# Will this change to a Trainium2 kernel pass its check?

The kernel runs 3 model parts in a row (nomic, lumina, bloom560) on the 8 cores of one Trainium2 chip. It is written with Tile and Bass and kept as a source tree under src/, which a build step joins into one file. The check builds it, runs it in the instruction-level simulator with the race detector on, and compares the outputs with a reference. The source before the change passes.

## The change

~~~diff
--- a/src/bloom/attend.py
+++ b/src/bloom/attend.py
@@ -76,7 +76,7 @@
     for h, to, other in ((0, lower, upper), (1, upper, lower)):
         moved = dve.do([done], nc.vector.tensor_copy, half[to, :], o[other, :, 2 * h + 1 - h])
     for h, rows in enumerate((lower, upper)):
-        k.free[1] = dve.do([moved], nc.vector.tensor_tensor, k.at("b_mix")[rows, :], o[rows, :, 2 * h + h], half[rows, :], ADD)
+        k.free[1] = k.t["b_mix"] = dve.do([moved], nc.vector.tensor_tensor, k.at("b_mix")[rows, :], o[rows, :, 2 * h + h], half[rows, :], ADD)
 def steps(k, scored):
     ready = first.x(k)
     yield
--- a/src/bloom/ffn.py
+++ b/src/bloom/ffn.py
@@ -47,7 +47,7 @@
 def down(k):
     yield from product(k, "b_down", 2, 0, lambda i: k.at("b_hid")[:, i, :], 4, KB, [k.t["b_hid"]])
     y, done = k.t["b_down"]
-    k.free[0] = k.dve.do([done], k.nc.vector.tensor_copy, k.at("b_part")[:].rearrange("p (b t) -> p b t", b=KB), y)
+    k.free[0] = k.t["b_part"] = k.dve.do([done], k.nc.vector.tensor_copy, k.at("b_part")[:].rearrange("p (b t) -> p b t", b=KB), y)
 def steps(k):
     yield from oproj(k)
     yield from hidden(k)
--- a/src/bloom/first.py
+++ b/src/bloom/first.py
@@ -2,7 +2,8 @@
 from src.common.names import ADD, MUL
 from src.lumina.mod import mod
 def part(k, o, n, products, ready):
-    return k.dve.do([ready], k.nc.vector.tensor_copy, k.at("b_part0")[:, o : o + n, :], products[:, :, 0, :])
+    k.t["b_part0"] = k.dve.do([ready], k.nc.vector.tensor_copy, k.at("b_part0")[:, o : o + n, :], products[:, :, 0, :])
+    return k.t["b_part0"]
 def x(k):
     nc, dve = k.nc, k.dve
     total = k.bank(0)[:, 0:128]
--- a/src/schedule.py
+++ b/src/schedule.py
@@ -94,7 +94,7 @@
         l_ffn.take(k)
         l_ffn.hidden(k, 0, once(1, lambda: k.stream.go(None, k.pe.now)))
         l_ffn.down(k, 0, iter(()))
-        k.section.finish(k.pool, [k.at("b_part0")], k.dve.now)
+        k.section.finish(k.pool, [k.at("b_part0")], k.t["b_part0"])
     ex.send("b_part0", k.at("b_part0")[:].rearrange("p b t -> p (b t)"))
     ex.send("sum0", l_ffn.part(k, 0))
     send_h(k, ex, 2)
@@ -138,7 +138,7 @@
         for _ in both(rows, drain):
             pass
         if sent:
-            k.section.finish(k.pool, [k.at(sent)], k.dve.now)
+            k.section.finish(k.pool, [k.at(sent)], k.t[sent])
 def pieces(q):
     t0, n = PARTS[q]
     for h in range(2):
~~~

## Review

The change replaces k.dve.now with the recorded mark of one write in k.section.finish, for b_part0, b_part and b_mix. Which code in src/schedule.py surrounds the two finish calls, and what values can sent take?

~~~text
$ cat -n src/schedule.py | sed -n '60,139p'
60	        setup.constants(k)
61	        cache.load_values(k)
62	        attention.run()
63	    ex.send_to_first("y0", k.at("n_y0")[:].rearrange("p h c -> p (h c)"), lambda: store_y0(k, ex))
64	    ex.next_group()
65	    ex.send("mixA", k.at("l_mixA")[:])
66	    ex.send("mixB", k.at("l_mixB")[:])
67	    with section(k, "lumina_oproj"):
68	        l_oproj.run(k)
69	    for q in range(len(PARTS)):
70	        with section(k, f"lumina_h{q}"):
71	            l_oproj.part(k, q)
72	        if q < 2:
73	            send_h(k, ex, q)
74	    ex.send("x16", k.at("b_x16")[:].rearrange("p b t -> p (b t)"))
75	    with section(k, "lumina_wait"):
76	        k.nc.scalar.preload_act_table_set(k.EXP_TANH)
77	        k.stream.open(BEHIND_OPROJ, k.pe.now)
78	        warm(k, 4, 24)
79	def send_h(k, ex, q):
80	    ex.send(f"h2_{q}", k.at(f"l_h{q}")[:].rearrange("p b j -> p (b j)"))
81	def after(n, side):
82	    for _ in range(n):
83	        yield
84	    yield from side
85	def once(n, call):
86	    for _ in range(n):
87	        yield
88	    call()
89	def both(*sides):
90	    while [side for side in sides if next(side, side) is not side]:
91	        yield
92	def lumina_ffn_and_bloom(k, ex):
93	    with section(k, "lumina_ffn0", k.act):
94	        l_ffn.take(k)
95	        l_ffn.hidden(k, 0, once(1, lambda: k.stream.go(None, k.pe.now)))
96	        l_ffn.down(k, 0, iter(()))
97	        k.section.finish(k.pool, [k.at("b_part0")], k.dve.now)
98	    ex.send("b_part0", k.at("b_part0")[:].rearrange("p b t -> p (b t)"))
99	    ex.send("sum0", l_ffn.part(k, 0))
100	    send_h(k, ex, 2)
101	    bloom = after(5, b_attend.steps(k, lambda scored: k.stream.open(BEHIND_SCORES, scored)))
102	    ffn_part(k, 1, bloom, after(7, l_ffn.rows(k, 0)))
103	    ex.send("sum1", l_ffn.part(k, 1))
104	    send_h(k, ex, 3)
105	    send_h(k, ex, 4)
106	    ex.next_group()
107	    ffn_part(k, 2, bloom, after(6, l_ffn.rows(k, 1)), behind=lambda: k.stream.open(BEHIND_H2, k.pe.now), drain=bloom, sent="b_mix")
108	    ex.send("b_mix", k.at("b_mix")[:])
109	    ex.send("sum2", l_ffn.part(k, 2))
110	    send_y1(k, ex, 0)
111	    send_y1(k, ex, 1)
112	    bloom = after(5, b_ffn.steps(k))
113	    ffn_part(k, 3, bloom, after(6, l_ffn.rows(k, 2)))
114	    ex.send("sum3", l_ffn.part(k, 3))
115	    send_y1(k, ex, 2)
116	    rows = after(3, l_ffn.rows(k, 3, (3, 4)))
117	    ffn_part(k, 4, both(bloom, rows), drain=bloom, sent="b_part")
118	    ex.send("sum4", l_ffn.part(k, 4))
119	    ex.send("b_parts", k.at("b_part")[:])
120	    with section(k, "lumina_rows3", k.act):
121	        for _ in rows:
122	            pass
123	    send_y1(k, ex, 3)
124	    with section(k, "lumina_rows4"):
125	        warm(k, 6, 4)
126	        l_ffn.last_rows(k, 4)
127	    send_y1(k, ex, 4)
128	    with section(k, "bloom_final"):
129	        final.run(k)
130	    k.nc.scalar.dma_start(k.outs[2][:, :], k.at("b_y2")[:])
131	def ffn_part(k, q, bloom, rows=iter(()), behind=None, drain=iter(()), sent=None):
132	    with section(k, f"lumina_ffn{q}", k.act):
133	        side = both(bloom, rows)
134	        l_ffn.hidden(k, q, side)
135	        if behind:
136	            behind()
137	        l_ffn.down(k, q, side)
138	        for _ in both(rows, drain):
139	            pass
~~~

The diff alone does not show what finish does with its last argument. Where in src/ are section and finish defined and used?

~~~text
$ grep -rnE 'section|def finish|\.finish\(' src
src/schedule.py:10:from src.common.section import section
src/schedule.py:21:    with section(k, "nomic_attention"):
src/schedule.py:35:    with section(k, "modulation"):
src/schedule.py:38:    with section(k, "nomic_tail", k.dve):
src/schedule.py:47:    with section(k, "nomic_rows"):
src/schedule.py:51:    with section(k, "bloom_keys"):
src/schedule.py:55:    with section(k, "lumina_attention", k.dve):
src/schedule.py:58:        k.section.finish(k.pool, [k.at(n) for n in ("l_zsA", "l_zsB", "l_w")], k.pe.now)
src/schedule.py:67:    with section(k, "lumina_oproj"):
src/schedule.py:70:        with section(k, f"lumina_h{q}"):
src/schedule.py:75:    with section(k, "lumina_wait"):
src/schedule.py:93:    with section(k, "lumina_ffn0", k.act):
src/schedule.py:97:        k.section.finish(k.pool, [k.at("b_part0")], k.dve.now)
src/schedule.py:120:    with section(k, "lumina_rows3", k.act):
src/schedule.py:124:    with section(k, "lumina_rows4"):
src/schedule.py:128:    with section(k, "bloom_final"):
src/schedule.py:132:    with section(k, f"lumina_ffn{q}", k.act):
src/schedule.py:141:            k.section.finish(k.pool, [k.at(sent)], k.dve.now)
src/common/section.py:13:    def finish(self, lane, tensors, *tickets):
src/common/section.py:17:def section(k, name, by=None):
src/common/section.py:18:    k.section, lane = s, by = Section(k), by or k.pool
src/common/core.py:11:        self.marks, self.section = {}, None
src/common/attn.py:70:        self.finish(self.items[i], mixed)
src/lumina/ffn.py:55:            k.section.finish(act, [k.arena.psum[2]], act.now)
src/lumina/ffn.py:58:    k.section.finish(k.pool, [k.at(f"l_part{q % 2}")], act.now)
src/lumina/attend.py:7:    finish = lambda item, mixed: k.section.finish(k.dve, [first], mixed) if item == before else None
src/lumina/z.py:19:        k.section.finish(k.pool, [k.at(name)], done)
~~~

The calls surrounding finish in src/schedule.py cover lines 97 and 141, with sent being b_mix or b_part; finish is defined at src/common/section.py line 13. How do finish and the end of a section wait and release tensors?

~~~text
$ cat -n src/common/section.py | sed -n '1,60p'
1	from contextlib import contextmanager
2	class Section:
3	    def __init__(self, k):
4	        self.k, self.done, self.listed, self.counts = k, {}, set(), {}
5	    def mark(self, lane, tensors):
6	        if lane.name not in self.k.marks:
7	            self.k.marks[lane.name] = self.k.tc.alloc_semaphore(f"mark_{lane.name}")
8	        sem = self.k.marks[lane.name]
9	        self.counts[sem] = self.counts.get(sem, 0) + 1
10	        lane.engine.nop().then_inc(sem, 1)
11	        self.done[sem, self.counts[sem]] = [t[:] for t in tensors]
12	        self.listed |= {t.name for t in tensors}
13	    def finish(self, lane, tensors, *tickets):
14	        lane.wait(*tickets)
15	        self.mark(lane, tensors)
16	@contextmanager
17	def section(k, name, by=None):
18	    k.section, lane = s, by = Section(k), by or k.pool
19	    with k.tc.tile_critical(name=name, done=s.done):
20	        yield
21	        lane.wait(k.pe.now, k.act.now, k.dve.now, k.pool.now)
22	        aps = (getattr(x, "bass_ap", None) for inst in k.nc.cur_bb.bb.instructions for x in (*inst.ins, *inst.outs))
23	        used = {ap.tensor.name for ap in aps if ap is not None} - s.listed
24	        s.mark(lane, [t for t in (*k.arena.tensors.values(), *k.arena.psum) if t.name in used])
~~~

Those lines did not yet show what now, do, at and free are. How does src/common/core.py define the marks and the lanes that finish receives?

~~~text
$ cat -n src/common/core.py | sed -n '1,80p'
1	from src.common import consts
2	from src.common.arena import Arena
3	from src.common.lanes import Lane
4	from src.common.plan import KEPT, ONCE, SLOTS
5	from src.common.stream import Stream
6	class Core:
7	    EXP_LN, EXP_TANH = "natural_log_exp_and_others", "exp_and_others"
8	    def __init__(self, tc, ins, outs, base, plan):
9	        nc = tc.nc
10	        self.tc, self.nc, self.ins, self.outs = tc, nc, ins, outs
11	        self.marks, self.section = {}, None
12	        self.pe, self.act, self.dve, self.pool, self.sp = (
13	            Lane(tc, e, n) for e, n in ((nc.tensor, "pe"), (nc.scalar, "act"), (nc.vector, "dve"), (nc.gpsimd, "pool"), (nc.sync, "sp"))
14	        )
15	        self.arena = Arena(nc, base, plan)
16	        self.at, self.bank, self.free = self.arena.at, self.arena.bank, self.arena.bank_free
17	        self.stream = Stream(self, SLOTS, KEPT, ONCE)
18	        self.t = {}
19	    @property
20	    def ident(self):
21	        return self.at("ident")[:]
22	    @property
23	    def ones(self):
24	        return self.at("ones")[:]
25	    @property
26	    def eps(self):
27	        return {e: self.at("eps")[:, i : i + 1] for i, e in enumerate((1e-5, 1e-6))}
28	    def vec(self, name):
29	        return consts.vec(self, name)
~~~

The diff shows the last writes of b_mix in src/bloom/attend.py, made in a loop over two row halves. What else in that file writes b_mix or stores in k.t under that name?

~~~text
$ cat -n src/bloom/attend.py | sed -n '1,80p'
1	from src.bloom import first
2	from src.bloom.norm import norm
3	from src.common.names import ADD, BF, EXP, MAX, MUL, X
4	def project(k):
5	    nc, pe, dve, act, hT = k.nc, k.pe, k.dve, k.act, k.t["b_hT"]
6	    wide = dve.do([hT], nc.vector.tensor_copy, k.at("b_hT2")[:], k.at("b_hT")[:].unsqueeze(3).to_broadcast([128, 8, 16, 2]))
7	    qk, wv = k.stream.take("b_qk"), k.stream.take("b_v")
8	    acc = k.bank(0)[:, 0:32].rearrange("p (n t) -> p n t", n=2)
9	    pe.wait(hT, k.free[0])
10	    for n in range(2):
11	        for b in range(8):
12	            inst = nc.tensor.matmul(acc[:, n, :], qk[:, b, n * 128 : n * 128 + 128], k.at("b_hT")[:, b, :], start=b == 0, stop=b == 7)
13	    done = pe.tick(inst)
14	    k.stream.release(qk, done)
15	    q = acc[:, 0, :]
16	    for h in range(2):
17	        rows = slice(64 * h, 64 * h + 64)
18	        dve.do([done, k.t["b_zero"]], nc.vector.tensor_scalar, k.at("b_qbd")[rows, h::34], q[rows, :], k.vec("bloom560_b_q")[rows, :], None, ADD)
19	    k.t["b_q"] = k.free[0] = dve.do([], nc.vector.tensor_scalar, k.at("b_kn")[:], acc[:, 1, :], k.vec("bloom560_b_k"), None, ADD)
20	    yield
21	    acc = k.bank(1)[0:32, 0:128]
22	    pe.do([k.free[1], k.t["b_small"], wide], nc.tensor.matmul, acc, k.ones[0:1, 0:32], k.at("b_bv")[:], start=True, stop=False)
23	    for b in range(8):
24	        inst = nc.tensor.matmul(acc, k.at("b_hT2")[:, b, :, :].rearrange("p t h -> p (t h)"), wv[:, b, :], start=False, stop=b == 7)
25	    done = pe.tick(inst)
26	    k.stream.release(wv, done)
27	    yield
28	    k.t["b_vn"] = k.free[1] = act.do([done], nc.scalar.copy, k.at("b_vn")[:], acc)
29	def softmax(k, scored):
30	    nc, pe, dve, act = k.nc, k.pe, k.dve, k.act
31	    s, sn = k.bank(2)[0:32, :], k.bank(0)[0:32, 0:1]
32	    pe.wait(k.t["b_q"], k.free[2], k.free[0])
33	    for b in range(16):
34	        lhsT = k.at("b_qbd")[:, 32 * b : 32 * b + 32]
35	        nc.tensor.matmul(s, lhsT, k.at("b_kT")[:, b, :, :], start=b == 0, stop=b == 15)
36	        inst = nc.tensor.matmul(sn, lhsT, k.at("b_kn")[:, b : b + 1], start=b == 0, stop=b == 15)
37	        if b in (5, 10):
38	            yield
39	    done = pe.tick(inst)
40	    scored(done)
41	    yield
42	    sc, pn = k.at("b_sc"), k.at("b_pn")
43	    dve.do([done, k.t["b_bias"]], nc.vector.scalar_tensor_tensor, sc[:, 0:512], s, 0.125, k.at("b_bias")[:], MUL, ADD)
44	    k.free[2] = k.free[0] = done = dve.do([], nc.vector.tensor_scalar, sc[:, 512:513], sn, 0.125, None, MUL)
45	    yield
46	    done = dve.do([done], nc.vector.tensor_reduce, k.at("b_negm")[:], sc[:], X, MAX, negate=True)
47	    done = act.do([done], nc.scalar.activation, sc[:], sc[:], EXP, bias=k.at("b_negm")[:], accum_out=k.at("b_sum")[:])
48	    yield
49	    yield
50	    done = dve.do([done], nc.vector.reciprocal, k.at("b_rec")[:], k.at("b_sum")[:])
51	    k.t["b_pn"] = dve.do([done], nc.vector.tensor_scalar, pn[:], sc[:], k.at("b_rec")[:], None, MUL)
52	    yield
53	def mix(k):
54	    nc, pe, dve, act = k.nc, k.pe, k.dve, k.act
55	    pn, pT = k.at("b_pn"), k.at("b_pT")
56	    tp = k.bank(0, BF)[:, 0:128].rearrange("p (j r) -> p j r", j=4)
57	    pe.wait(k.t["b_pn"], k.free[0])
58	    for j in range(4):
59	        inst = nc.tensor.transpose(tp[:, j, :], pn[:, 128 * j : 128 * j + 128], k.ident[0:32, 0:32])
60	    k.free[0] = turned = act.do([pe.tick(inst)], nc.scalar.copy, pT[:], tp)
61	    last = dve.do([k.t["b_pn"]], nc.vector.tensor_copy, k.at("b_last")[:], pn[:, 512:513])
62	    diag = dve.do([last], nc.vector.tensor_scalar, k.at("b_diag")[:], k.ident[0:32, 0:32], k.at("b_last")[:], None, MUL)
63	    yield
64	    o = k.bank(1)[:, 0:64].rearrange("p (b c) -> p b c", b=16)
65	    pe.do([diag, k.t["b_vn"], k.free[1]], nc.tensor.matmul, o[:, :, 0::3], k.at("b_vn")[:], k.at("b_diag")[:].rearrange("p (b h) -> p b h", h=2), start=True, stop=False, skip_group_check=True)
66	    pe.wait(turned, k.t["b_vv"])
67	    for b in range(16):
68	        for h in range(2):
69	            for j in (0, 2):
70	                values = k.at("b_vv")[:, b, h, j : j + 2, :].rearrange("p j e -> p (j e)")
71	                inst = nc.tensor.matmul(o[:, b, 2 * h : 2 * h + 2], values, pT[:, j : j + 2, 2 * b + h], start=False, stop=(b, h, j) == (15, 1, 2), skip_group_check=True)
72	        if b % 4 == 3 and b < 15:
73	            yield
74	    done, half = pe.tick(inst), k.at("b_half")
75	    lower, upper = slice(0, 64), slice(64, 128)
76	    for h, to, other in ((0, lower, upper), (1, upper, lower)):
77	        moved = dve.do([done], nc.vector.tensor_copy, half[to, :], o[other, :, 2 * h + 1 - h])
78	    for h, rows in enumerate((lower, upper)):
79	        k.free[1] = dve.do([moved], nc.vector.tensor_tensor, k.at("b_mix")[rows, :], o[rows, :, 2 * h + h], half[rows, :], ADD)
80	def steps(k, scored):
~~~

finish makes its lane wait for the tickets and then marks with a nop; the section end waits on pe, act, dve and pool and lists used tensors not yet listed. How do Lane.wait, do, tick and now in src/common/lanes.py count tickets and skip waits?

~~~text
$ cat -n src/common/lanes.py | sed -n '1,60p'
1	class Lane:
2	    def __init__(self, tc, engine, name):
3	        self.engine, self.name = engine, name
4	        self.sem, self.count, self.seen = tc.alloc_semaphore(name), 0, {}
5	    def tick(self, inst):
6	        inst.then_inc(self.sem, 1)
7	        self.count += 1
8	        return self, self.count
9	    def wait(self, *tickets):
10	        for ticket in tickets:
11	            source, count = ticket or (self, 0)
12	            if self.seen.get(source.name, 0) < count:
13	                self.engine.wait_ge(source.sem, count)
14	                self.seen[source.name] = count
15	    def do(self, tickets, call, *args, **kw):
16	        self.wait(*tickets)
17	        return self.tick(call(*args, **kw))
18	    @property
19	    def now(self):
20	        return self, self.count
21	class Load:
22	    def __init__(self, tc, name):
23	        self.sem, self.name, self.count = tc.alloc_semaphore(name), name, 0
24	    def tick(self, inst):
25	        inst.then_inc(self.sem, 16)
26	        self.count += 16
27	        return self, self.count
~~~

The grep for finish showed calls at lines 55 and 58 of src/lumina/ffn.py, the latter on k.pool. Which instructions there write b_part0 through part and which touch pool or dve around the finish calls?

~~~text
$ cat -n src/lumina/ffn.py | sed -n '1,80p'
1	from src.bloom import first
2	from src.common.names import ADD, BF, MUL, TANH
3	from src.lumina.config import FB, KB, PARTS
4	from src.lumina.mod import mod
5	def take(k):
6	    k.t["l_ffn"] = {name: [k.stream.take(f"l_{name}") for _ in range(3)] for name in ("gate", "up", "down")}
7	def weights(k, name, b, f):
8	    units = k.t["l_ffn"][name]
9	    return units[f // 4][:, b, f % 4 * 128 : f % 4 * 128 + 128] if name == "down" else units[b // 4][:, b % 4, f * 128 : f * 128 + 128]
10	def part(k, q):
11	    size = 8 * KB * PARTS[q][1]
12	    return k.at(f"l_part{q % 2}")[:, 0:size].rearrange("p (r c) -> p r c", r=8)
13	def hidden(k, q, side):
14	    nc, pe, act, dve = k.nc, k.pe, k.act, k.dve
15	    x, hid = k.at(f"l_h2_{q}")[:].rearrange("p r (b j) -> p b r j", b=KB), k.at(f"l_hid{q % 2}")
16	    act_free, w = k.t.get(f"l_hid_free{q % 2}"), 8 * PARTS[q][1]
17	    for f in range(FB):
18	        i = f % 2
19	        banks, done = (4 + i, 6 + i), []
20	        tanh, silu = k.at(f"l_tanh{i}")[:, 0:w], k.at(f"l_silu{i}")[:, 0:w]
21	        for bank, name in zip(banks, ("gate", "up")):
22	            ps = k.bank(bank)[:, 0:w]
23	            pe.wait(k.free[bank])
24	            for b in range(KB):
25	                inst = nc.tensor.matmul(ps, weights(k, name, b, f), x[:, b], start=b == 0, stop=b == KB - 1)
26	            done.append(pe.tick(inst))
27	            if bank == banks[0]:
28	                t = act.do([done[0], k.t.get(f"l_tanh{i}")], nc.scalar.activation, tanh, ps, TANH, scale=0.5)
29	                s = k.free[bank] = k.t[f"l_tanh{i}"] = dve.do([t], nc.vector.scalar_tensor_tensor, silu, tanh, 1.0, ps, ADD, MUL)
30	            if f < FB - 1 and (w > 128 or bank == banks[1]):
31	                next(side, None)
32	        if (q, f) == (len(PARTS) - 1, FB - 1):
33	            for unit in k.t["l_ffn"]["gate"] + k.t["l_ffn"]["up"]:
34	                k.stream.release(unit, done[1])
35	        k.free[banks[1]] = k.t["l_hid"] = dve.do([s, done[1], act_free], nc.vector.scalar_tensor_tensor, hid[:, f, 0:w], silu, 0.5, ps, MUL, MUL)
36	    next(side, None)
37	def down(k, q, side):
38	    nc, pe, act = k.nc, k.pe, k.act
39	    n = PARTS[q][1]
40	    w, hid = 8 * n, k.at(f"l_hid{q % 2}")
41	    per, out = 512 // w, part(k, q).rearrange("p r (o j) -> p o r j", o=KB)
42	    pe.wait(k.t["l_hid"])
43	    for o in range(0, KB, per):
44	        left = (KB - o) // per - 1
45	        bank = 7 - left % 4
46	        pe.wait(k.free[bank])
47	        for i in range(per):
48	            for b in range(FB):
49	                inst = nc.tensor.matmul(k.bank(bank)[:, w * i : w * i + w], weights(k, "down", b, o + i), hid[:, b, 0:w], start=b == 0, stop=b == FB - 1)
50	        done = pe.tick(inst)
51	        src = k.bank(bank)[:, 0 : w * per].rearrange("p (o r j) -> p o r j", o=per, r=8)
52	        taken = first.part(k, o, per, src, done) if q == 0 and o < 8 else None
53	        k.free[bank] = act.do([done, taken], nc.scalar.copy, out[:, o : o + per], src)
54	        if left == 2:
55	            k.section.finish(act, [k.arena.psum[2]], act.now)
56	        next(side, None)
57	    k.t[f"l_hid_free{q % 2}"] = done
58	    k.section.finish(k.pool, [k.at(f"l_part{q % 2}")], act.now)
59	def rows(k, q, banks=(3, 3)):
60	    nc, pe, act, dve = k.nc, k.pe, k.act, k.dve
61	    t0, n = PARTS[q]
62	    parts, s = k.at(f"l_sum{q}"), k.at("l_s")[:, :, 0 : KB * n]
63	    for i in range(4):
64	        dve.do([], nc.vector.tensor_tensor, s[:, i, :], parts[:, i, :], parts[:, i + 4, :], ADD)
65	        if i % 2:
66	            yield
67	    for i, m in ((0, 2), (1, 3), (0, 1)):
68	        done = dve.do([dve.now], nc.vector.tensor_tensor, s[:, i, :], s[:, i, :], s[:, m, :], ADD)
69	    yield
70	    ready = residual(k, q, slice(0, KB), s[:, 0, :], done)[1]
71	    for half in range(2):
72	        yield
73	        done, bank = turn(k, q, half, banks[half], ready), banks[half]
74	        lane, copy = (act, nc.scalar.copy) if half else (dve, nc.vector.tensor_copy)
75	        k.free[bank] = lane.do([done], copy, k.at(f"l_rows{q}")[:, 768 * half : 768 * half + 768], k.bank(bank, BF)[0:n, 0:768])
76	def last_rows(k, q):
77	    nc, pe, act, dve = k.nc, k.pe, k.act, k.dve
78	    n = PARTS[q][1]
79	    parts, w, sums, ready = k.at(f"l_sum{q}"), KB // 2 * n, [], []
80	    for half in range(2):
~~~

Tickets are cumulative counts per lane, and act waits for b_part0's write (src/lumina/ffn.py lines 52-53) before pool's mark at line 58. b_part is written at line 50 of src/bloom/ffn.py. What else do steps and product in that file do on dve or pool before and after that write?

~~~text
$ cat -n src/bloom/ffn.py | sed -n '1,60p'
1	from src.bloom.config import KB
2	from src.bloom.norm import norm
3	from src.common.linear import Weights, project
4	from src.common.names import ADD, MUL, TANH
5	def product(k, name, units, bank, rhs, nk, nb, ready):
6	    ps = k.bank(bank)[:, 0 : nb * 16].rearrange("p (b t) -> p b t", b=nb)
7	    k.pe.wait(k.free[bank], *ready)
8	    per = nb // units
9	    for u in range(units):
10	        w = Weights(k, name, 1, nk, per * 128)
11	        w.take()
12	        for i in range(per):
13	            inst = project(k, ps[:, u * per + i, :], w, i * 128, rhs, nk)
14	            if nk * (i + 1) == 16 and i + 1 < per:
15	                yield
16	        done = k.pe.tick(inst)
17	        w.release(done)
18	        if u % 2 and u + 1 < units:
19	            yield
20	    k.t[name] = ps, done
21	def oproj(k):
22	    nc, dve = k.nc, k.dve
23	    yield from product(k, "b_o", 4, 0, lambda i: k.at("b_every")[:, i, :], 8, KB, [])
24	    yield
25	    (y, done), x1 = k.t["b_o"], k.at("b_x1")
26	    k.free[0] = done = dve.do([done], nc.vector.tensor_tensor, x1[:], y, k.at("b_x")[:], ADD)
27	    done = dve.do([done], nc.vector.tensor_tensor, x1[:], x1[:], k.vec("bloom560_b_o").unsqueeze(2).to_broadcast([128, KB, 16]), ADD)
28	    cast = k.act.do([done], nc.scalar.copy, k.at("b_xb")[:], x1[:])
29	    yield
30	    yield from norm(k, x1, k.at("b_xb"), cast, "g_m", "b_m")
31	def hidden(k):
32	    nc, dve, act = k.nc, k.dve, k.act
33	    yield from product(k, "b_up", 2, 1, lambda i: k.at("b_hT")[:, i, :], 8, 4, [k.t["b_hT"]])
34	    yield
35	    u, done = k.t["b_up"]
36	    pre, cube, t = (k.at(n)[:] for n in ("b_pre", "b_cube", "b_tanh"))
37	    k.free[1] = done = dve.do([done], nc.vector.tensor_tensor, pre, u, k.vec("bloom560_b_up").unsqueeze(2).to_broadcast([128, 4, 16]), ADD)
38	    done = dve.do([done], nc.vector.tensor_tensor, cube, pre, pre, MUL)
39	    done = dve.do([done], nc.vector.tensor_scalar, cube, cube, 0.044715, 1.0, MUL, ADD)
40	    done = dve.do([done], nc.vector.tensor_tensor, cube, cube, pre, MUL)
41	    yield
42	    done = act.do([done], nc.scalar.activation, t, cube, TANH, scale=0.7978845608028654)
43	    yield
44	    done = dve.do([done], nc.vector.scalar_tensor_tensor, t, t, 1.0, pre, ADD, MUL)
45	    k.t["b_hid"] = dve.do([done], nc.vector.tensor_scalar, k.at("b_hid")[:], t, 0.5, None, MUL)
46	    yield
47	def down(k):
48	    yield from product(k, "b_down", 2, 0, lambda i: k.at("b_hid")[:, i, :], 4, KB, [k.t["b_hid"]])
49	    y, done = k.t["b_down"]
50	    k.free[0] = k.dve.do([done], k.nc.vector.tensor_copy, k.at("b_part")[:].rearrange("p (b t) -> p b t", b=KB), y)
51	def steps(k):
52	    yield from oproj(k)
53	    yield from hidden(k)
54	    yield from down(k)
~~~

product stores under its name argument and shown callers pass b_o, b_up and b_down. The finish waits for b_part0, b_mix and b_part are all on k.pool, so work on pool later in the section may have leaned on them. Which lines in src/ issue work on pool or gpsimd?

~~~text
$ grep -rnE 'pool|gpsimd' src
src/bloom/norm.py:14:    r = n.rstd_by_pool()
src/bloom/setup.py:9:    nc, pool, bias = k.nc, k.pool, k.at("b_bias")
src/bloom/setup.py:10:    k.t["b_dist"] = pool.do([pool.now], nc.gpsimd.iota, bias[:].rearrange("p (j n) -> p j n", j=4), [[-1, 4], [-4, 128]], base=S, channel_multiplier=0, allow_small_or_imprecise_dtypes=True)
src/bloom/setup.py:11:    k.t["b_zero"] = pool.do([pool.now], nc.gpsimd.memset, k.at("b_qbd")[:], 0.0)
src/schedule.py:58:        k.section.finish(k.pool, [k.at(n) for n in ("l_zsA", "l_zsB", "l_w")], k.pe.now)
src/schedule.py:97:        k.section.finish(k.pool, [k.at("b_part0")], k.dve.now)
src/schedule.py:141:            k.section.finish(k.pool, [k.at(sent)], k.dve.now)
src/common/norm.py:48:    def rstd_by_pool(self):
src/common/norm.py:51:        return k.pool.do([moved, k.pool.now], k.nc.gpsimd.tensor_tensor, self.r, self.ln, k.at("eps")[:, 2:3].to_broadcast([128, self.width]), POW)
src/common/section.py:18:    k.section, lane = s, by = Section(k), by or k.pool
src/common/section.py:21:        lane.wait(k.pe.now, k.act.now, k.dve.now, k.pool.now)
src/common/core.py:12:        self.pe, self.act, self.dve, self.pool, self.sp = (
src/common/core.py:13:            Lane(tc, e, n) for e, n in ((nc.tensor, "pe"), (nc.scalar, "act"), (nc.vector, "dve"), (nc.gpsimd, "pool"), (nc.sync, "sp"))
src/common/consts.py:14:    nc, pool = k.nc, k.pool
src/common/consts.py:16:    zero = pool.tick(nc.gpsimd.memset(ident, 0.0))
src/common/consts.py:17:    pool.tick(nc.gpsimd.memset(k.at("ones")[:], 1.0))
src/common/consts.py:19:        pool.tick(nc.gpsimd.memset(k.at("eps")[:, i : i + 1], eps))
src/common/consts.py:20:    pool.wait(zero)
src/common/consts.py:21:    k.t["const"] = pool.tick(nc.gpsimd.affine_select(out=ident, in_=ident, compare_op=mybir.AluOpType.not_equal, fill=1.0, base=0, pattern=[[-1, 128]], channel_multiplier=1))
src/common/consts.py:28:        k.t["cond" if lane is cond else "rows"] = lane.tick(k.nc.gpsimd.dma_start(k.at("rows")[first : first + n, :], src.rearrange("(n p) -> n p", p=128)))
src/common/heads.py:2:    nc, dve, pool = k.nc, k.dve, k.pool
src/common/heads.py:5:    pool.do([zeroed, pool.now], nc.gpsimd.memset, k.at("kT")[64:65, :, :], 1.0)
src/common/heads.py:6:    k.t["ones"] = pool.do([pool.now], nc.gpsimd.memset, k.at("v")[:, :, :, 64:65], 1.0)
src/common/heads.py:9:    k.t["zeroed"] = k.pool.do([k.pe.now, k.pool.now], k.nc.gpsimd.memset, k.at("qT")[64:65, :, :], 0.0)
src/nomic/oproj.py:35:        k.t["n_res"] = k.pool.do([*k.t["n_xb"].values(), k.pool.now], nc.gpsimd.tensor_scalar, x[:, b, :], norm.c[:, b, :], gain[:, b : b + 1], None, MUL)
src/lumina/fold.py:4:    pool, nc = k.pool, k.nc
src/lumina/fold.py:6:        pool.do([pool.now], nc.gpsimd.memset, k.at(name)[:], 0.0)
src/lumina/fold.py:8:        k.t["l_ones"] = pool.do([pool.now], nc.gpsimd.memset, k.at("l_ones")[row : row + 1, :], 1.0)
src/lumina/ffn.py:58:    k.section.finish(k.pool, [k.at(f"l_part{q % 2}")], act.now)
src/lumina/qkv.py:35:    nc, act, dve, pool, i = k.nc, k.act, k.dve, k.pool, t % 2
src/lumina/qkv.py:46:    k.t[f"l_rot{t}"] = k.t[f"l_rs_free{i}"] = pool.do(
src/lumina/qkv.py:47:        [done, scale, k.t.get(f"l_rot_free{t % LAG}"), pool.now], nc.gpsimd.tensor_tensor, rot[:], a[:], rs[:].unsqueeze(2).to_broadcast([128, 6, 64]), MUL)
src/lumina/z.py:19:        k.section.finish(k.pool, [k.at(name)], done)
~~~

pool does tensor work in rstd_by_pool, called from src/bloom/norm.py line 14, between finish waits. Which tensors does src/common/norm.py have pool read and write, and which tickets order them with dve?

~~~text
$ cat -n src/common/norm.py | sed -n '1,58p'
1	from src.common.names import ADD, EXP, IDENT, LN, MUL, POW, SQUARE
2	from src.common.warm import warm
3	class Norm:
4	    def __init__(self, k, x, c, sq, ln, r, nb, width, group, eps, banks):
5	        self.k, self.x, self.c, self.sq, self.ln, self.r = k, x, c, sq, ln, r
6	        self.nb, self.width, self.group, self.eps = nb, width, group, eps
7	        self.banks = banks
8	        self.sum, self.var = (k.bank(b)[:, 0:width] for b in banks)
9	    def add(self, b, xb, ticket):
10	        k = self.k
11	        k.pe.wait(ticket, k.free[self.banks[0]] if b == 0 else None)
12	        inst = k.nc.tensor.matmul(self.sum, k.ones, xb, start=b == 0, stop=b == self.nb - 1)
13	        self.summed = k.pe.tick(inst)
14	    def deviations(self, ready):
15	        k, n, g = self.k, self.nb * 128, self.group
16	        k.dve.wait(ready, self.summed)
17	        self.centered, self.squared = {}, {}
18	        for b in range(0, self.nb, g):
19	            mean = self.sum.unsqueeze(1).to_broadcast([128, g, self.width])
20	            self.centered[b] = k.dve.tick(k.nc.vector.scalar_tensor_tensor(self.c[:, b : b + g, :], mean, -1.0 / n, self.x[:, b : b + g, :], MUL, ADD))
21	            self.squared[b] = k.act.do([self.centered[b]], k.nc.scalar.activation, self.sq[:, b : b + g, :], self.c[:, b : b + g, :], SQUARE)
22	        k.free[self.banks[0]] = self.centered[b]
23	    def squares_of(self, b):
24	        k = self.k
25	        k.pe.wait(self.squared[b], k.free[self.banks[1]] if b == 0 else None)
26	        for i in range(b, b + self.group):
27	            inst = k.nc.tensor.matmul(self.var, k.ones, self.sq[:, i, :], start=i == 0, stop=i == self.nb - 1)
28	        self.squares = k.pe.tick(inst)
29	    def center(self, ready, fill=0):
30	        self.deviations(ready)
31	        if fill:
32	            warm(self.k, self.banks[1], fill)
33	        for b in range(0, self.nb, self.group):
34	            self.squares_of(b)
35	    def apply(self, ready, gain, bias, out):
36	        k, half, done = self.k, self.nb // 2, {}
37	        k.act.wait(self.summed)
38	        for b0 in (0, half):
39	            c = self.c[:, b0 : b0 + half, :]
40	            t = k.dve.do([ready], k.nc.vector.tensor_tensor, c, c, self.r.unsqueeze(1).to_broadcast([128, half, self.width]), MUL)
41	            for b in range(b0, b0 + half):
42	                scale, shift = gain[:, b : b + 1], bias[:, b : b + 1]
43	                if b == b0:
44	                    done[b] = k.act.do([t], k.nc.scalar.activation, out[:, b, :], self.c[:, b, :], IDENT, scale=scale, bias=shift)
45	                else:
46	                    done[b] = k.dve.do([t, self.summed], k.nc.vector.tensor_scalar, out[:, b, :], self.c[:, b, :], scale, shift, MUL, ADD)
47	        return done
48	    def rstd_by_pool(self):
49	        k = self.k
50	        moved = k.free[self.banks[1]] = k.dve.do([self.squares], k.nc.vector.tensor_scalar, self.ln, self.var, 1.0 / (self.nb * 128), self.eps, MUL, ADD)
51	        return k.pool.do([moved, k.pool.now], k.nc.gpsimd.tensor_tensor, self.r, self.ln, k.at("eps")[:, 2:3].to_broadcast([128, self.width]), POW)
52	    def rstd(self):
53	        k = self.k
54	        k.act.wait(self.squares)
55	        done = k.act.tick(k.nc.scalar.activation(self.ln, self.var, LN, scale=1.0 / (self.nb * 128), bias=k.eps[self.eps]))
56	        k.free[self.banks[1]] = done
57	        k.act.wait(done)
58	        return k.act.tick(k.nc.scalar.activation(self.r, self.ln, EXP, scale=-0.5))
~~~

rstd_by_pool has pool read self.ln only after moved, a dve ticket later than the earlier dve reads of self.r, which closes pool leaning on dve there. The section code passes a done mapping to tc.tile_critical, and the lines so far do not show how Tile uses it. What do the docs say a done entry must cover?

~~~text
$ grep -rnE 'done=|`done`|tile_critical' docs
(library or docs, not printed)
~~~

The docs grep pointed to 02-tile.md lines 118-160. What must a done count cover, and what may its waiters assume?

~~~text
$ cat -n docs/trainium-docs/programming-models/02-tile.md | sed -n '116,168p'
(library or docs, not printed)
~~~

02-tile.md says a listed value must be true for its tiles and that Tile adds the later waits; product's callers leave no key collision. The act mark at src/common/section.py lines 21-24 still covers the rest of the body. Does the check agree that the narrower waits order every access?

## Verdict

1. The change replaces dve.now with the ticket of the last write of b_part0, b_mix or b_part in pool's wait before the mark (src/schedule.py 97, 141; src/common/section.py 13-15).
2. Ticket too early: Lane.tick counts one DVE semaphore upward (src/common/lanes.py 5-14). The b_mix key ends on the second half of the loop (src/bloom/attend.py 78-79), b_part has one write (src/bloom/ffn.py 50), and b_part0 keeps its last piece. No later write of these appears in the generators read. Closed.
3. b_part0: down issues no other DVE work with an empty side, so the ticket equals dve.now; ACT also waits for it (src/lumina/ffn.py 52-53).
4. Missing ticket or key collision: line 138 of src/schedule.py drains bloom first; product stores b_o, b_up and b_down. Closed.
5. Other DVE work, such as l_rows at src/lumina/ffn.py 75: unlisted tensors keep the ACT mark after waits on all four lanes (src/common/section.py 21-24), and by 02-tile.md Tile has later code wait for it where that code hinges on what the body did with them.
6. Pool arithmetic: rstd_by_pool waits for moved, a later DVE ticket than earlier reads of self.r (src/common/norm.py 50-51). Closed.
7. Heaviest risk: pool leaning on the wider wait inside library internals that were not read; likely harmless. The kernel passes.

Forecast: passes.

## The check

~~~text
tile_stack_nomic_lumina_bloom560.py: 45 modules, 1804 lines
Relative error of output 0 in the simulator: 3.199e-03
Relative error of output 1 in the simulator: 3.838e-03
Relative error of output 2 in the simulator: 6.006e-03
1 passed
~~~

## What the pass rests on

The changed kernel passed. The b_part ticket is the candidate: its copy may precede the act work that pool awaits at src/lumina/ffn.py line 58. Which lanes do residual, turn and last_rows use in lines 76-107, and could act learn of the b_part copy there?

~~~text
$ cat -n src/lumina/ffn.py | sed -n '76,107p'
76	def last_rows(k, q):
77	    nc, pe, act, dve = k.nc, k.pe, k.act, k.dve
78	    n = PARTS[q][1]
79	    parts, w, sums, ready = k.at(f"l_sum{q}"), KB // 2 * n, [], []
80	    for half in range(2):
81	        total = k.bank(4 + half)[:, 0:w]
82	        pe.wait(k.free[4 + half])
83	        for r in range(8):
84	            inst = nc.tensor.matmul(total, k.ident, parts[:, r, w * half : w * half + w], start=r == 0, stop=r == 7)
85	        sums.append((total, pe.tick(inst)))
86	    for half, (total, done) in enumerate(sums):
87	        k.free[4 + half], done = residual(k, q, slice(6 * half, 6 * half + 6), total, done)
88	        ready.append(done)
89	    for half in range(2):
90	        done = turn(k, q, half, 6 + half, ready[half])
91	        lane, copy = (dve, nc.vector.tensor_copy) if half else (act, nc.scalar.copy)
92	        k.free[6 + half] = lane.do([done], copy, k.at(f"l_rows{q}")[:, 768 * half : 768 * half + 768], k.bank(6 + half, BF)[0:n, 0:768])
93	def residual(k, q, blocks, total, done):
94	    dve, nc, (t0, n), nb = k.dve, k.nc, PARTS[q], blocks.stop - blocks.start
95	    y, yT = (k.at(f"l_{name}{q % 2}")[:, blocks, 0:n] for name in ("y", "yT"))
96	    gate = mod(k, 5)[:, blocks].unsqueeze(2).to_broadcast([128, nb, n])
97	    read = dve.do([done, k.t.get(f"l_y{q % 2}")], nc.vector.tensor_tensor, y, total.rearrange("p (b j) -> p b j", b=nb), gate, MUL)
98	    k.t[f"l_y{q % 2}"] = dve.do([read, k.t.get(f"l_yT{q % 2}")], nc.vector.tensor_tensor, yT, y, k.at("l_res")[:, blocks, t0 : t0 + n], ADD)
99	    return read, k.t[f"l_y{q % 2}"]
100	def turn(k, q, half, bank, ready):
101	    n = PARTS[q][1]
102	    yT, ps = k.at(f"l_yT{q % 2}")[:, :, 0:n], k.bank(bank, BF)[0:n, 0:768]
103	    k.pe.wait(ready, k.free[bank])
104	    for i in range(6):
105	        inst = k.nc.tensor.transpose(ps[:, 128 * i : 128 * i + 128], yT[:, 6 * half + i, :], k.ident)
106	    k.t[f"l_yT{q % 2}"] = done = k.pe.tick(inst)
107	    return done
~~~

How many times the side generators advance before b_part is written depends on the block counts. Which values do D, FB and KB have in src/lumina/config.py, lines 1 to 21?

~~~text
$ cat -n src/lumina/config.py | sed -n '1,21p'
1	ALL8 = ("core_a", "core_b", "hbm")
2	SHARDS = {
3	    "lumina_w_mod": (None, ALL8),
4	    "lumina_b_mod": (ALL8,),
5	    "lumina_w_q": (None, ALL8),
6	    "lumina_w_k": (None, ALL8),
7	    "lumina_w_v": (None, ALL8),
8	    "lumina_w_gate": (None, ALL8),
9	    "lumina_w_up": (None, ALL8),
10	    "lumina_w_down": (ALL8,),
11	}
12	T, D, FF = 1024, 1536, 4096
13	KB = D // 128
14	FB = 4
15	HEADS = 3
16	QT = KT = 8
17	ITEMS = ((0, 0, 1), (0, 1, 4), (0, 4, 8), (1, 0, 4), (1, 4, 8), (2, 0, 4), (2, 4, 6), (2, 6, 8))
18	OWN = 128
19	PARTS = ((0, 16), (16, 32), (48, 32), (80, 32), (112, 16))
20	MOST = max(n for _, n in PARTS)
21	EPS = 1e-6
~~~

The yields of product in src/bloom/ffn.py depend on KB of bloom. Which values do D and KB have in src/bloom/config.py, lines 1 to 18?

~~~text
$ cat -n src/bloom/config.py | sed -n '1,18p'
1	ALL8 = ("core_a", "core_b", "hbm")
2	SHARDS = {
3	    "bloom560_w_q": (None, ALL8),
4	    "bloom560_w_k": (None, ALL8),
5	    "bloom560_w_v": (None, ALL8),
6	    "bloom560_b_q": (ALL8,),
7	    "bloom560_b_k": (ALL8,),
8	    "bloom560_b_v": (ALL8,),
9	    "bloom560_k_past": (None, ALL8),
10	    "bloom560_v_past": (None, ALL8),
11	    "bloom560_w_up": (None, ALL8),
12	    "bloom560_b_up": (ALL8,),
13	    "bloom560_w_down": (ALL8,),
14	    "bloom560_slope": (ALL8,),
15	}
16	B, D, FF, S = 16, 1024, 4096, 512
17	KB = D // 128
18	EPS = 1e-5
~~~

residual works on dve and turn on pe; with FB 4 and KB 12, ffn4 advances its side four times in hidden and three in down. The 20 steps of ffn3 and ffn4 reach b_part at the seventeenth (13 in ffn3), at line 36, after l_hid. Does the race detector notice if pool waits only for the matmul ticket?

The ticket of the b_part copy guards the read by the b_parts send: pool waits for it before the nop that marks b_part. The copy follows l_hid on dve, and the act copies in down that pool awaits at src/lumina/ffn.py line 58 depend on dve only up to l_hid or earlier. With the matmul ticket under the key, nothing seen orders the dve write of b_part before the send reads it, so a data race is likely.

~~~diff
--- a/src/bloom/ffn.py
+++ b/src/bloom/ffn.py
@@ -47,7 +47,8 @@
 def down(k):
     yield from product(k, "b_down", 2, 0, lambda i: k.at("b_hid")[:, i, :], 4, KB, [k.t["b_hid"]])
     y, done = k.t["b_down"]
-    k.free[0] = k.t["b_part"] = k.dve.do([done], k.nc.vector.tensor_copy, k.at("b_part")[:].rearrange("p (b t) -> p b t", b=KB), y)
+    k.t["b_part"] = done
+    k.free[0] = k.dve.do([done], k.nc.vector.tensor_copy, k.at("b_part")[:].rearrange("p (b t) -> p b t", b=KB), y)
 def steps(k):
     yield from oproj(k)
     yield from hidden(k)
~~~

The build likely succeeds and the race detector likely raises RaceCondition on b_part, between the dve tensor_copy in src/bloom/ffn.py and the read by the b_parts send.

~~~text
tile_stack_nomic_lumina_bloom560.py: 45 modules, 1805 lines
E   concourse.bass_interp.WorkerRaceCondition: Worker process crashed during simulation: 1 (exit code 1), 2 (exit code 1), 3 (exit code 1), 4 (exit code 1), 5 (exit code 1), 6 (exit code 1), 7 (exit code 1), 8 (exit code 1)
E   Worker 1 raised bass_rust.RaceCondition: Single-core race (core 0)
E   READ(timed_kernel/b_part_7215) without proper synchronization with prior op WRITE(timed_kernel/b_part_7215) which is DVE instruction #503, but this READ is only synchronized with DVE instructions through #502.
E   Prior Instruction I-7217 : DVE TensorCopy wait:S[pe]>=574 out=[dt.bfloat16@timed_kernel/b_part_7215_set:[[128, 128], [1, 128]]] in=[dt.float32@banks0_set:[[1024, 128], [1, 128]]]  update:S[dve]++1 layer=timed_kernel
E   Current Instruction I-7302 :  PL RemoteDMABroadcastHostgenTriggerAnt wait:S[mark_pool]>=22 out=[dt.bfloat16@timed_kernel/b_parts_5352_set:[[1024, 128], [1, 1024]]] in=[dt.bfloat16@timed_kernel/b_part_7215_set:[[128, 128], [1, 128]]] contiguous_bytes=256 remote_sem=159 remote_sem_name=collective_6_88 local_sem_update=SyncUpdate(sync_type='semaphore', id=173, ant_name='DMAHOSTGEN2_88', update_mode='sem-add-imm', update_value=16, update_reg=None) src_stride_d=0 src_stride_i=262144 src_stride_j=0 dst_stride_s=256 dst_stride_i=262144 dst_stride_j=0 dim_i=128 dim_j=1 dst_shared=False cce=0 cce_dtype=0 replica_group_size=8 port_peer_only=False  layer=timed_kernel
E   Prior WRITE AP: PhysicalAccessPattern(ap=[[128, 128], [1, 128]], offset=0, dtype=dt.bfloat16, dynamic_ap_info=None, memref='timed_kernel/b_part_7215', memsetref='timed_kernel/b_part_7215_set', shape_register=None, bass_ap=None)
E   Current READ AP: PhysicalAccessPattern(ap=[[128, 128], [1, 128]], offset=0, dtype=dt.bfloat16, dynamic_ap_info=None, memref='timed_kernel/b_part_7215', memsetref='timed_kernel/b_part_7215_set', shape_register=None, bass_ap=None)
E   Shadow view of prior WRITE:2840
E   Shadow view of current READ:2840
E   Prior Instruction Traceback:
E     File "test_sim_stack_nomic_lumina_bloom560.py", line 1161, in test_tile_stack_nomic_lumina_bloom560
E       _rtest()
E     File "test_sim_stack_nomic_lumina_bloom560.py", line 867, in test_tile_stack_nomic_lumina_bloom560
E       _ret = tile_stack_nomic_lumina_bloom560_kernel(tc, ins, outs)
E     File "src/main.py:8, in tile_stack_nomic_lumina_bloom560_kernel
E       schedule__run(tc, ins, outs)
E     File "src/schedule.py:178, in schedule__run
E       schedule__lumina_ffn_and_bloom(k, ex)
E     File "src/schedule.py:117, in schedule__lumina_ffn_and_bloom
E       schedule__ffn_part(k, 4, schedule__both(bloom, rows), drain=bloom, sent="b_part")
E     File "src/schedule.py:134, in schedule__ffn_part
E       lumina_ffn__hidden(k, q, side)
E     File "src/lumina/ffn.py:36, in lumina_ffn__hidden
E       next(side, None)
E     File "src/schedule.py:90, in schedule__both
E       while [side for side in sides if next(side, side) is not side]:
E     File "src/schedule.py:90, in schedule__both
E       while [side for side in sides if next(side, side) is not side]:
E     File "src/schedule.py:84, in schedule__after
E       yield from side
E     File "src/bloom/ffn.py:55, in bloom_ffn__steps
E       yield from bloom_ffn__down(k)
E     File "src/bloom/ffn.py:51, in bloom_ffn__down
E       k.free[0] = k.dve.do([done], k.nc.vector.tensor_copy, k.at("b_part")[:].rearrange("p (b t) -> p b t", b=bloom_config__KB), y)
E     File "src/common/lanes.py:17, in do
E       return self.tick(call(*args, **kw))
E   Current Instruction Traceback:
E     File "test_sim_stack_nomic_lumina_bloom560.py", line 1161, in test_tile_stack_nomic_lumina_bloom560
E       _rtest()
E     File "test_sim_stack_nomic_lumina_bloom560.py", line 867, in test_tile_stack_nomic_lumina_bloom560
...
E     File "concourse/bass.py", line 830, in remote_dma_broadcast_einops
E   caused by RuntimeError: in instruction I-7302: OpDebugInfo(OpDebugInfoData { op_name: None, tensorizer_id: None, filename: Some("tile_stack_nomic_lumina_bloom560.py"), lineno: Some(459), bass_funcname: Some("common_exchange__Exchange.send"), kernel_name: Some("test_tile_stack_nomic_lumina_bloom560:timed_kernel"), 
E   (The other workers' errors are in this exception's `raised`, and on stderr.)
1 failed
~~~

## Why

The changed kernel passes. For b_part, pool still waits for the DVE copy in src/bloom/ffn.py: line 141 of src/schedule.py hands that copy's ticket to finish, which waits on the dve semaphore before its nop increments mark_pool, and the b_parts send waits for mark_pool. With the matmul's ticket stored under the key instead, the run ended in RaceCondition: the send's read of b_part was synchronized with DVE through #502, while the copy was #503. The runs do not isolate the waits for b_mix and b_part0; for b_part0, act also waits for each copy (src/lumina/ffn.py lines 52-53), and pool waits for act at line 58. In these runs, b_part's send held where pool's wait before the mark reached the copy's count, and failed where the wait named only the preceding matmul.

Read before the verdict: src/schedule.py:60-139, src/common/section.py:1-60, src/common/core.py:1-80, src/bloom/attend.py:1-80, src/common/lanes.py:1-60, src/lumina/ffn.py:1-80, src/bloom/ffn.py:1-60, src/common/norm.py:1-58, docs/trainium-docs/programming-models/02-tile.md:116-168.
